# Will this change to a Trainium2 kernel pass its check?

The kernel runs 3 model parts in a row (whispe, codegen350, persimmon) on the 8 cores of one Trainium2 chip. It is written with Tile and Bass and kept as a source tree under src/, which a build step joins into one file. The check builds it, runs it in the instruction-level simulator with the race detector on, and compares the outputs with a reference. The source before the change passes.

## The change

~~~diff
--- a/src/persimmon/config.py
+++ b/src/persimmon/config.py
@@ -5,10 +5,11 @@
 PIECES = ((0, 512), (512, 512), (1024, 512), (1536, 256), (1792, 256))
 DOWN = (2, 3, 4, 5, 6, 7, 0, 1)
 STORES = ((0, 5),)
-WD = [(2, 0), (4, 0), (6, 0), (2, 1), (0, 0), (4, 1), (6, 1), (0, 1)] + [(k, n) for n in (2, 3) for k in (2, 4, 6, 0)]
+WD = [(2, 0), (4, 0), (6, 0), (2, 1), (0, 0), (4, 1), (6, 1), (0, 1)] + [(k, n) for n in (2, 3, 4) for k in (2, 4, 6, 0)]
 BLOCK = 5
 TILE0 = 20
-LOADS = [*(f"wu{c + 8 * f}" for c in range(8) for f in range(2)), *(f"wd{k}{n}" for k, n in WD), "bd"]
+UP = [f"wu{c + 8 * f}" for c in range(8) for f in range(2)]
+LOADS = [*UP[:6], "bd", *UP[6:], *(f"wd{k}{n}" for k, n in WD)]
 def load(name):
     return len(FIRST) + len(SECOND) + LOADS.index(name)
 
--- a/src/persimmon/ffn.py
+++ b/src/persimmon/ffn.py
@@ -27,7 +27,7 @@
 def wait_weights(K, n, T, half):
     if T == 0:
         for k in DOWN[4 * half : 4 * half + 4 : 2]:
-            K.pe.wait_ge(*landed(K, load(f"wd{k}{min(n, 3)}")))
+            K.pe.wait_ge(*landed(K, load(f"wd{k}{n}")))
 def down_first(K, n, T):
     if (n, T) == (0, 0):
         K.pe.wait_ge(K.sem.sq, 6)
--- a/src/persimmon/loads.py
+++ b/src/persimmon/loads.py
@@ -1,16 +1,16 @@
-from src.common.kit import quarter, row
+from src.common.kit import row
 from src.common.stream import gated
-from src.persimmon.config import WD
-BEHIND = {1: ["r_h0"], 6: ["r_h4"], 20: ["r_h5"]}
+from src.persimmon.config import PIECES, WD
+BEHIND = {1: ["r_h0"], 6: ["r_h4"], 21: ["r_h5"]}
 def loads(K):
     S, m, w = K.sem, K.mem, lambda n: K.ins["persimmon_" + n]
     wu = w("w_up").rearrange("(f p c) n -> p f c n", f=2, c=8)
     wd = w("w_down").rearrange("(k p) n -> p k n", p=128)
     gates = {0: [(S.fu, 8)], 2: [(S.q, 9), (S.tab, 1)], 4: [(S.q, 9)], 6: [(S.zp, 3)]}
-    out = [
-        *[(m.wu3[:, 8 * f + c], wu[:, f, c]) for c in range(8) for f in range(2)],
-        *[(m.wd3[:, k : k + 2, quarter(n, 512)], wd[:, k : k + 2, quarter(n, 512)], *gates[k]) for k, n in WD],
-        (m.bd3[:], row(w("b_down")), (S.dn, 12)),
-    ]
+    up = [(m.wu3[:, 8 * f + c], wu[:, f, c]) for c in range(8) for f in range(2)]
+    bias = (m.bd3[:], row(w("b_down")), (S.dn, 12))
+    cols = [slice(first, first + width) for first, width in PIECES]
+    down = [(m.wd3[:, k : k + 2, cols[n]], wd[:, k : k + 2, cols[n]], *gates[k]) for k, n in WD]
+    out = [*up[:6], bias, *up[6:], *down]
     return gated(K, out, BEHIND)
 
~~~

## Review

The diff moves the load of bd3 from last to seventh place, adds a fifth piece to WD, and shifts the BEHIND key 20 to 21. Its helper gated comes from src/common/stream.py. Where are gated, landed, LOADS, load and BEHIND defined and used across src/?

~~~text
$ grep -rnE 'gated|landed|LOADS|BEHIND|bd3|wd3|\bdn\b' src
src/schedule.py:6:from src.common.outputs import landed_rows, store
src/schedule.py:10:from src.persimmon.out import landed_on
src/schedule.py:29:        landed_rows(K, K.sp, folds, got)
src/schedule.py:36:    landed_on(K, K.dve, 0)
src/common/outputs.py:4:def landed_rows(K, eng, folds, got):
src/common/arena.py:18:A3, END_A3 = lay(BASE, ("wd3", [128, 8, 2048], BF))
src/common/arena.py:24:    ("relu3", [128, 4, 256], F32), ("bd3", [1, 2048], BF), ("brow", [128, 1024], BF),
src/common/arena.py:52:assert A3["wd3"][2] + 6 * 4096 <= A["wq1"][2]
src/common/stream.py:13:def gated(K, loads, behind):
src/common/stream.py:17:def landed(K, k):
src/common/ffn.py:29:        ins.then_inc(S.dn, 1)
src/common/ffn.py:35:    eng.wait_ge(S.dn, d + 1)
src/common/sems.py:8:    up ge dn ea ev
src/whispe/config.py:5:LOADS = "x0 x1 x2 x3 wq x4 x5 wk wv wo0 wo1 wo2 wo3 wu0 wu1 wd0 wd1 xq0 xq1 xq2 xq3".split()
src/whispe/config.py:7:    return LOADS.index(name)
src/whispe/norm_in.py:2:from src.common.stream import landed
src/whispe/norm_in.py:7:    K.dve.wait_ge(*landed(K, load(f"x{i}")))
src/whispe/ffn.py:2:from src.common.stream import landed
src/whispe/ffn.py:9:            K.pe.wait_ge(*landed(K, load("wu0")))
src/whispe/ffn.py:10:            K.pe.wait_ge(*landed(K, load("wu1")))
src/whispe/ffn.py:15:            K.act.wait_ge(K.sem.dn, 4)
src/whispe/ffn.py:24:        K.pe.wait_ge(*landed(K, load("wd0")))
src/whispe/ffn.py:32:            K.pe.wait_ge(*landed(K, load("wd1")))
src/whispe/qkv.py:2:from src.common.stream import landed
src/whispe/qkv.py:13:        K.pe.wait_ge(*landed(K, load(name)))
src/whispe/qkv.py:24:    K.pe.wait_ge(*landed(K, load("wv")))
src/whispe/oproj.py:5:from src.common.stream import landed
src/whispe/oproj.py:36:            K.dve.wait_ge(*landed(K, load(f"xq{j}")))
src/whispe/oproj.py:42:            K.pe.wait_ge(*landed(K, load(f"wo{s // 2}")))
src/persimmon/fuse.py:2:from src.common.stream import landed
src/persimmon/fuse.py:7:    K.act.wait_ge(*landed(K, load(f"wu{8 + c}")))
src/persimmon/fuse.py:13:    K.dve.wait_ge(*landed(K, load(f"wu{c}")))
src/persimmon/fuse.py:36:                    K.pe.wait_ge(*landed(K, load(f"wu{c}")))
src/persimmon/config.py:1:from src.codegen350.config import LOADS as SECOND
src/persimmon/config.py:2:from src.whispe.config import LOADS as FIRST
src/persimmon/config.py:11:LOADS = [*(f"wu{c + 8 * f}" for c in range(8) for f in range(2)), *(f"wd{k}{n}" for k, n in WD), "bd"]
src/persimmon/config.py:13:    return len(FIRST) + len(SECOND) + LOADS.index(name)
src/persimmon/order.py:3:from src.common.outputs import landed_rows
src/persimmon/order.py:25:            landed_rows(K, K.pool, (4,), K.sem.got10)
src/persimmon/ffn.py:4:from src.common.stream import landed
(65 lines in all)
~~~

The hits place gated and landed at src/common/stream.py lines 13 and 17, and bd3 beside relu3 in src/common/arena.py line 24. The list stopped at 40 of 65 lines. How does src/common/stream.py issue each load, apply a gate tuple and the behind table, and number the semaphore that landed waits on?

~~~text
$ cat -n src/common/stream.py | sed -n '1,40p'
1	from src.common.exchange import HERE
2	from src.common.sems import RING
3	def stream(K, first, loads, depth=RING):
4	    ring = K.sem.ring
5	    for k, (dst, src, *gates) in enumerate(loads, first):
6	        for gate in gates:
7	            K.sp.wait_ge(*gate)
8	        if k >= RING:
9	            K.sp.wait_ge(ring[k % RING], 16 * (k // RING))
10	        if k >= depth and depth < RING:
11	            K.sp.wait_ge(ring[(k - depth) % RING], 16 * ((k - depth) // RING + 1))
12	        K.sp.dma_start(out=dst, in_=src).then_inc(ring[k % RING], 16)
13	def gated(K, loads, behind):
14	    for at, arrivals in behind.items():
15	        loads[at] = (*loads[at], *((getattr(K.sem, name), HERE) for name in arrivals))
16	    return loads
17	def landed(K, k):
18	    return K.sem.ring[k % RING], 16 * (k // RING + 1)
19	def by_chunk(ap):
20	    return ap.rearrange("(p c) n -> p c n", c=8)
~~~

stream.py lines 6 to 12 issue loads in list order on K.sp; a gate is waited on just before its load, so the moved bd3 gate now holds back every later load. Hazards: a cycle through (S.dn, 12), bytes of bd3 written while an earlier tenant lives, wd3 columns of piece 4, BEHIND positions. In src/common/arena.py, which tiles share bd3's and wd3's bytes?

~~~text
$ cat -n src/common/arena.py | sed -n '1,62p'
1	from math import prod
2	from concourse import mybir
3	from src.common.kit import BF, F32
4	BASE, TOP = 16512, 229344
5	def lay(at, *rows):
6	    plan = {}
7	    for name, shape, dtype in rows:
8	        plan[name] = (shape, dtype, at)
9	        at += (prod(shape[1:]) * (4 if dtype == F32 else 2) + 31) // 32 * 32
10	    return plan, at
11	A, END_A = lay(
12	    BASE,
13	    ("x", [128, 6, 1024], BF), ("h1", [128, 8, 768], BF),
14	    ("wq1", [128, 8, 128], BF), ("wk1", [128, 8, 128], BF), ("wv1", [128, 8, 128], BF),
15	    ("bo1", [1, 1024], BF),
16	)
17	A2, _ = lay(BASE, ("tmp3", [128, 4, 1024], BF), ("wide", [128, 2, 4, 128], BF))
18	A3, END_A3 = lay(BASE, ("wd3", [128, 8, 2048], BF))
19	B, END_B = lay(END_A, ("wo1", [128, 8, 1024], BF), ("wu1", [128, 8, 512], BF), ("wd1", [128, 4, 1024], BF))
20	B2, END_B2 = lay(
21	    END_A,
22	    ("w3", [128, 8, 1024], BF),
23	    ("turn_q", [128, 2, 256], BF), ("turn_1", [128, 2, 256], F32), ("turn_2", [128, 2, 256], F32), ("turn_v", [128, 256], BF),
24	    ("relu3", [128, 4, 256], F32), ("bd3", [1, 2048], BF), ("brow", [128, 1024], BF),
25	)
26	C, END_C = lay(
27	    END_B,
28	    ("wq2", [128, 8, 128], BF), ("wk2", [128, 8, 128], BF), ("wv2", [128, 8, 128], BF),
29	    ("wo2", [128, 1024], BF), ("wu2", [128, 8, 512], BF), ("wd2", [128, 4, 1024], BF),
30	)
31	D, END_D = lay(END_C, ("wu3", [128, 16, 1024], BF))
32	E, END_E = lay(
33	    END_D,
34	    ("ident", [128, 128], BF), ("ones", [128, 128], BF), ("sel", [128, 2, 32], BF),
35	    ("quad", [128, 4, 32], F32), ("mask_qk", [128, 128], BF), ("mask_kq", [128, 128], BF),
36	    ("swap", [128, 128], BF), ("s16", [128, 16], F32), ("s32", [128, 32], F32), ("half", [128, 1], F32),
37	    ("veca", [128, 2, 8], BF), ("vecqk", [1, 256], BF), ("vecb", [12, 256], BF), ("vecp", [128, 2, 2, 8], BF), ("cola", [128, 2, 8], F32), ("colqk", [128, 2], F32), ("colb", [128, 4, 12], F32), ("colp", [128, 2, 2, 8], F32),
38	    ("bd12", [33, 1024], BF),
39	    ("vecq", [128, 256], BF), ("spread", [128, 128], BF), ("tableq", [128, 4, 256], BF),
40	    ("cos", [128, 512], BF), ("sin", [128, 512], BF), ("rcos", [128, 4, 16], BF), ("rsin", [128, 4, 16], BF),
41	    ("stat1", [128, 6, 2, 6], F32), ("mv1", [128, 6, 2], F32), ("rstd1", [128, 6], F32),
42	    ("qn", [128, 768], BF), ("kn", [128, 768], BF), ("qa", [128, 2, 768], BF), ("ka", [128, 2, 768], BF), ("v", [128, 6, 2, 65], BF),
43	    ("mcol", [128, 2, 4], BF), ("mpart", [128, 2, 2], BF), ("pT", [128, 4, 2, 256], BF), ("rsum", [128, 4], F32),
44	    ("mix", [128, 5, 2, 128], BF), ("mixT", [128, 2, 256], BF), ("mixg", [32, 3, 8, 128], BF), ("mixgT", [128, 2, 8, 32], BF), ("xq", [128, 3, 256], BF), ("z", [128, 3, 256], F32),
45	    ("stat", [128, 6, 6], F32), ("mv", [128, 6, 2], F32), ("var", [128, 6], F32), ("rstd", [128, 6], F32),
46	    ("cent", [128, 2, 256], F32), ("hq", [128, 2, 256], BF), ("hT", [128, 6, 256], BF),
47	    ("every", [128, 3, 8, 256], BF), ("hid", [128, 2, 4, 256], BF), ("part", [128, 2, 2, 1024], BF), ("pe", [128, 3, 2, 1024], BF),
48	    ("y", [128, 5, 256], BF), ("y3", [128, 5, 128], BF),
49	)
50	E1, _ = lay(E["mixg"][2], ("bcol", [128, 16, 32], BF), ("bup3", [128, 8], F32))
51	PRELUDE = ("s16", "s32")
52	assert A3["wd3"][2] + 6 * 4096 <= A["wq1"][2]
53	assert END_A3 <= END_A and END_B2 <= END_B and END_E <= TOP, (END_A3 - END_A, END_B2 - END_B, END_E - TOP)
54	class Arena:
55	    def __init__(self, nc, stack):
56	        stack.enter_context(nc.sbuf_tensor("arena", [128, TOP - BASE], mybir.dt.uint8))
57	        self.psum = stack.enter_context(nc.psum_tensor("banks", [128, 8 * 512], F32))
58	        self.placed = []
59	        for plan in (A, A2, A3, B, B2, C, D, E, E1):
60	            for name, (shape, dtype, at) in plan.items():
61	                t = nc.alloc_sbuf_tensor_at(name, shape, dtype, offset=at)
62	                setattr(self, name, t)
~~~

arena.py lines 13 to 28 put bd3 at END_A+26112 to END_A+30208, inside wd1 at END_A+24576 to END_A+32768 (16384+8192 before wd1). wd3 is laid at BASE over x and h1 and later tiles. Which lines increment or wait on dn, load bd3 or read it and brow, and use wd1 or wd3?

~~~text
$ grep -rnE 'S\.dn\b|sem\.dn\b|\bbd3\b|\bbrow\b|\bwd1\b|\bwd3\b|load\("bd"\)|r_h[045]\b' src
src/common/arena.py:18:A3, END_A3 = lay(BASE, ("wd3", [128, 8, 2048], BF))
src/common/arena.py:19:B, END_B = lay(END_A, ("wo1", [128, 8, 1024], BF), ("wu1", [128, 8, 512], BF), ("wd1", [128, 4, 1024], BF))
src/common/arena.py:24:    ("relu3", [128, 4, 256], F32), ("bd3", [1, 2048], BF), ("brow", [128, 1024], BF),
src/common/arena.py:52:assert A3["wd3"][2] + 6 * 4096 <= A["wq1"][2]
src/common/ffn.py:29:        ins.then_inc(S.dn, 1)
src/common/ffn.py:35:    eng.wait_ge(S.dn, d + 1)
src/common/sems.py:19:    r_h0 r_h1 r_h2 r_h3 r_h4 r_h5
src/whispe/config.py:5:LOADS = "x0 x1 x2 x3 wq x4 x5 wk wv wo0 wo1 wo2 wo3 wu0 wu1 wd0 wd1 xq0 xq1 xq2 xq3".split()
src/whispe/ffn.py:15:            K.act.wait_ge(K.sem.dn, 4)
src/whispe/ffn.py:19:    return [(K.mem.hid[:, b % 2, k, :], K.mem.wd1[:, k, :]) for k in range(4)]
src/whispe/ffn.py:32:            K.pe.wait_ge(*landed(K, load("wd1")))
src/whispe/loads.py:15:        *[(m.wd1[:, k : k + 2], wd[:, k : k + 2]) for k in (0, 2)],
src/persimmon/fuse.py:43:        K.act.copy(out=m.brow[:, 512 * n : 512 * n + 512], in_=m.bank(n)).then_inc(S.be, 1)
src/persimmon/fuse.py:48:        ins = K.pe.matmul(out[:, t : t + 1], lhsT=m.brow[:, 128 * t : 128 * t + 128], rhs=m.ones[:, 0:1], start=True, stop=True)
src/persimmon/ffn.py:24:        K.dve.wait_ge(S.dn, 20)
src/persimmon/ffn.py:37:    return [(hid(K)[:, k, :], K.mem.wd3[:, k, :]) for k in DOWN]
src/persimmon/loads.py:4:BEHIND = {1: ["r_h0"], 6: ["r_h4"], 20: ["r_h5"]}
src/persimmon/loads.py:12:        *[(m.wd3[:, k : k + 2, quarter(n, 512)], wd[:, k : k + 2, quarter(n, 512)], *gates[k]) for k, n in WD],
src/persimmon/loads.py:13:        (m.bd3[:], row(w("b_down")), (S.dn, 12)),
src/persimmon/out.py:14:        K.pe.wait_ge(*landed(K, load("bd")))
src/persimmon/out.py:18:        K.pe.matmul(out[rows_of(j)], lhsT=m.ones[0:1, 0:32], rhs=m.bd3[0:1, first + w * j : first + w * j + w], start=True, stop=False)
src/codegen350/config.py:7:LOADS = "wq wk wv wo wu0 wu1 wu2 wu3 wd0 wd1 wd2 wd3".split()
src/codegen350/ffn.py:15:    K.act.wait_ge(K.sem.dn, 12)
src/codegen350/ffn.py:35:        for name in ("wo", "wd0", "wd1", "wd2", "wd3"):
~~~

whispe/ffn.py line 19 pairs slices of hid and wd1, common/ffn.py lines 29 and 35 carry S.dn, and codegen350/ffn.py line 15 waits for 12 of dn. Nothing but bd3's own gate mentions dn 12 in persimmon loads. How does common/ffn.py count dn, and which matmul or copy raises it?

~~~text
$ cat -n src/common/ffn.py | sed -n '1,60p'
1	from src.common.exchange import deal_rows
2	from src.common.kit import ACT, halves_first
3	def slot_of(K, t):
4	    return K.mem.bank(t % 4 // 2)[:, 256 * (t % 2) : 256 * (t % 2) + 256]
5	def bank_of(K, d):
6	    return K.mem.bank(d - 14 if d in (14, 15) else 2 + d % 4)
7	def up(K, t, m, weight, chunks, rhs):
8	    S = K.sem
9	    if t >= 4 and t % 2 == 0:
10	        K.pe.wait_ge(S.ge, t - 2)
11	    for c in range(chunks):
12	        ins = K.pe.matmul(slot_of(K, t), lhsT=weight[:, c, 128 * m : 128 * m + 128], rhs=rhs(c), start=c == 0, stop=c == chunks - 1)
13	    ins.then_inc(S.up, 1)
14	def gelu(K, t, bias, hid):
15	    K.act.wait_ge(K.sem.up, t + 2 - t % 2)
16	    K.act.activation(out=halves_first(hid), in_=slot_of(K, t), func=ACT.Gelu_apprx_tanh, bias=bias).then_inc(K.sem.ge, 1)
17	def down(K, i, n, T, terms, start=True, stop=True, cols=None):
18	    S, d = K.sem, 4 * i + 2 * n + T
19	    first, width = cols or (512 * n, 512)
20	    e = d // 2
21	    if e >= 2 and start:
22	        K.pe.wait_ge((S.ea, S.ev)[T], e - 1)
23	    for k, (l, r) in enumerate(terms):
24	        ins = K.pe.matmul(
25	            bank_of(K, d)[:, 0:width], lhsT=l[:, 128 * T : 128 * T + 128], rhs=r[:, first : first + width],
26	            start=start and k == 0, stop=stop and k == len(terms) - 1,
27	        )
28	    if stop:
29	        ins.then_inc(S.dn, 1)
30	def keep(K, i, n, T, dst, sent=()):
31	    S, d = K.sem, 4 * i + 2 * n + T
32	    eng = (K.act, K.dve)[T]
33	    for gate in sent:
34	        eng.wait_ge(*gate)
35	    eng.wait_ge(S.dn, d + 1)
36	    (K.act.copy if T == 0 else K.dve.tensor_copy)(out=dst, in_=bank_of(K, d)[:, 0 : dst.shape[-1]]).then_inc((S.ea, S.ev)[T], 1)
37	def deal(K, i, n, dst, src, arrival, sent):
38	    S, e = K.sem, 2 * i + n
39	    K.pool.wait_ge(S.ea, e + 1)
40	    K.pool.wait_ge(S.ev, e + 1)
41	    deal_rows(K, dst, src, arrival, sent)
~~~

The grep of dn placed the common increment at common/ffn.py line 29, and persimmon/ffn.py line 24 waits for dn 20, lines 27 to 30 hold the wait of the changed hunk, and line 37 names wd3. Which columns of wd3 does each piece n read after wait_weights, and what stands before and after those matmuls?

~~~text
$ cat -n src/persimmon/ffn.py | sed -n '1,70p'
1	from src.common import ffn, quadnorm
2	from src.common.exchange import deal_rows
3	from src.common.kit import ACT, ALU, halves_first
4	from src.common.stream import landed
5	from src.persimmon.config import BLOCK, CHUNKS, DOWN, PIECES, TILE0, load
6	def hid(K):
7	    return K.mem.hid[:].rearrange("p b m t -> p (b m) t")
8	def up(K, m):
9	    if m == 0:
10	        K.pe.wait_ge(K.sem.fu, CHUNKS)
11	        K.pe.wait_ge(*quadnorm.arrived(K, 5))
12	    ffn.up(K, TILE0 + m, m, K.mem.w3, CHUNKS, lambda c: quadnorm.gathered(K, 2, c))
13	def relu(K, m):
14	    S, mem, t = K.sem, K.mem, TILE0 + m
15	    K.act.wait_ge(S.up, t + 2 - t % 2)
16	    if m == 0:
17	        K.act.wait_ge(S.bu, 1)
18	    if m >= 4:
19	        K.act.wait_ge(S.sq, m - 3)
20	    r = mem.relu3[:, m % 4, :]
21	    K.act.activation(out=r, in_=ffn.slot_of(K, t), func=ACT.Relu, bias=mem.bup3[:, m : m + 1]).then_inc(S.ge, 1)
22	    K.dve.wait_ge(S.ge, t + 1)
23	    if m == 0:
24	        K.dve.wait_ge(S.dn, 20)
25	    split = r.rearrange("q (s T p) -> q s T p", T=2, s=8)
26	    K.dve.tensor_tensor(out=halves_first(hid(K)[:, m, :]), in0=split, in1=split, op=ALU.mult).then_inc(S.sq, 1)
27	def wait_weights(K, n, T, half):
28	    if T == 0:
29	        for k in DOWN[4 * half : 4 * half + 4 : 2]:
30	            K.pe.wait_ge(*landed(K, load(f"wd{k}{min(n, 3)}")))
31	def down_first(K, n, T):
32	    if (n, T) == (0, 0):
33	        K.pe.wait_ge(K.sem.sq, 6)
34	    wait_weights(K, n, T, 0)
35	    ffn.down(K, BLOCK, n, T, terms(K)[:4], stop=False, cols=PIECES[n])
36	def terms(K):
37	    return [(hid(K)[:, k, :], K.mem.wd3[:, k, :]) for k in DOWN]
38	def down(K, n, T):
39	    S, mem = K.sem, K.mem
40	    if (n, T) == (0, 0):
41	        K.pe.wait_ge(S.sq, 8)
42	    wait_weights(K, n, T, 1)
43	    ffn.down(K, BLOCK, n, T, terms(K)[4:], start=False, cols=PIECES[n])
44	    part = mem.part[:].rearrange("p T a c -> p T (a c)")
45	    sent = [(S.sent_p0, 96), (S.sent_p1, 64)] if n == 0 else []
46	    cols = slice(PIECES[n][0], sum(PIECES[n]))
47	    ffn.keep(K, BLOCK, n, T, part[:, T, cols], sent)
48	    if T == 1:
49	        K.pool.wait_ge(S.ea, 2 * BLOCK + n + 1)
50	        K.pool.wait_ge(S.ev, 2 * BLOCK + n + 1)
51	        deal_rows(K, landing(K, n), part[:, :, cols], S.r_l[n], S.sent)
52	def landing(K, n):
53	    first, width = PIECES[n]
54	    if n == 4:
55	        return K.mem.pe[:, 0, :, 0:width]
56	    return K.mem.pe[:, 1:3].rearrange("q s T c -> q (s T c)").rearrange("q (n T c) -> q n T c", n=4, T=2)[:, n, :, 0:width]
~~~

common/ffn.py line 18 counts d=4i+2n+T and line 29 raises dn once per finished group, and persimmon/ffn.py lines 35 and 43 read per PIECES entry, while line 30, as printed before the change, waits for min(n, 3). The fuse.py lines from the first grep wait for wu loads on ACT, DVE and PE; bd3's gate now holds back those from wu3 on. What does the whole fusion need?

~~~text
$ cat -n src/persimmon/fuse.py | sed -n '1,60p'
1	from src.common.kit import ACT, ALU
2	from src.common.stream import landed
3	from src.persimmon.config import load
4	UP = 4
5	def upper(K, c):
6	    S, m = K.sem, K.mem
7	    K.act.wait_ge(*landed(K, load(f"wu{8 + c}")))
8	    if c >= 4:
9	        K.act.wait_ge(S.fu, c - 3)
10	    K.act.activation(out=m.tmp3[:, c % 4, :], in_=m.wu3[:, 8 + c, :], func=ACT.Copy, scale=m.colp[:, 0, 1, c : c + 1]).then_inc(S.fa, 1)
11	def lower(K, c):
12	    S, m = K.sem, K.mem
13	    K.dve.wait_ge(*landed(K, load(f"wu{c}")))
14	    if c == 0:
15	        K.dve.wait_ge(S.zp, 3)
16	    K.dve.wait_ge(S.fa, c + 1)
17	    g0 = m.colp[:, 0, 0, c : c + 1]
18	    K.dve.scalar_tensor_tensor(out=m.w3[:, c, :], in0=m.wu3[:, c, :], scalar=g0, in1=m.tmp3[:, c % 4, :], op0=ALU.mult, op1=ALU.add).then_inc(S.fu, 1)
19	def chunk(K, c):
20	    upper(K, c)
21	    lower(K, c)
22	def columns(K):
23	    m = K.mem
24	    src = m.colp[:, 1].rearrange("p f c -> p (f c)").unsqueeze(2).broadcast_to([128, 16, 32])
25	    K.dve.tensor_copy(out=m.bcol[:], in_=src).then_inc(K.sem.bc, 1)
26	def bias_rows(K):
27	    S, m = K.sem, K.mem
28	    K.pe.wait_ge(S.bc, 1)
29	    K.pe.wait_ge(S.ea, 8)
30	    K.pe.wait_ge(S.ev, 8)
31	    for n in range(2):
32	        for s in range(4):
33	            for g in range(4):
34	                c = 4 * s + g
35	                if n == 0:
36	                    K.pe.wait_ge(*landed(K, load(f"wu{c}")))
37	                ins = K.pe.matmul(
38	                    m.bank(n)[32 * g : 32 * g + 32], lhsT=m.bcol[:, c, :], rhs=m.wu3[:, c, 512 * n : 512 * n + 512], start=s == 0, stop=s == 3
39	                )
40	        ins.then_inc(S.br, 1)
41	    for n in range(2):
42	        K.act.wait_ge(S.br, n + 1)
43	        K.act.copy(out=m.brow[:, 512 * n : 512 * n + 512], in_=m.bank(n)).then_inc(S.be, 1)
44	def bias_sum(K):
45	    S, m, out = K.sem, K.mem, K.mem.bank(7)[:, 0:8]
46	    K.pe.wait_ge(S.be, 2)
47	    for t in range(8):
48	        ins = K.pe.matmul(out[:, t : t + 1], lhsT=m.brow[:, 128 * t : 128 * t + 128], rhs=m.ones[:, 0:1], start=True, stop=True)
49	    ins.then_inc(S.bs, 1)
50	    K.dve.wait_ge(S.bs, 1)
51	    up = m.colb[:, 2:4, UP : UP + 4].rearrange("p v r -> p r v")
52	    K.dve.scalar_tensor_tensor(
53	        out=m.bup3[:].rearrange("p (r v) -> p r v", v=2), in0=out.rearrange("p (r v) -> p r v", v=2), scalar=1.0 / 32, in1=up, op0=ALU.mult, op1=ALU.add
54	    ).then_inc(S.bu, 1)
~~~

fuse.py line 7 puts an ACT wait for wu8+c and line 13 a DVE wait for wu{c} before each chunk; with bd3 seventh, chunks 3 to 7 now need S.dn at 12, and lines 29 and 30 put ea and ev 8 before the PE reads. Where are chunk, upper, lower, bias_rows, the ffn steps and loads called, in which order?

~~~text
$ grep -rnE 'fuse\b|chunk\(|upper\(|lower\(|bias_rows|bias_sum|down\(|\bloads\(|stream\(|\bBLOCK|range\(3\)' src
src/schedule.py:19:    stream.stream(K, 0, first_loads.first_loads(K))
src/schedule.py:20:    whispe_weights = first_loads.loads(K)
src/schedule.py:21:    stream.stream(K, first.load("wo0"), whispe_weights[:2])
src/schedule.py:23:    stream.stream(K, first.load("wo2"), whispe_weights[2:])
src/schedule.py:24:    stream.stream(K, first.load("xq0"), first_loads.own_tokens(K))
src/schedule.py:25:    stream.stream(K, second.load("wq"), second_loads.loads(K))
src/schedule.py:26:    stream.stream(K, third.load("wu0"), third_loads.loads(K))
src/common/stream.py:3:def stream(K, first, loads, depth=RING):
src/common/stream.py:19:def by_chunk(ap):
src/common/ffn.py:17:def down(K, i, n, T, terms, start=True, stop=True, cols=None):
src/common/sems.py:33:        self.r_mix = [getattr(self, f"r_mix{b}") for b in range(3)]
src/whispe/config.py:3:BLOCKS, TILES, CHUNKS = 3, 6, 8
src/whispe/norm_in.py:44:def wait_chunk(K, b, c):
src/whispe/order.py:4:from src.persimmon import fuse
src/whispe/order.py:63:    for x in range(3):
src/whispe/order.py:129:            fuse.chunk(K, m // 2)
src/whispe/order.py:142:            fuse.columns(K)
src/whispe/order.py:155:            ffn.down(K, b, n, T)
src/whispe/ffn.py:26:        ffn.down(K, b, n, T, terms(K, b)[:2], stop=False)
src/whispe/ffn.py:27:def down(K, b, n, T):
src/whispe/ffn.py:33:    ffn.down(K, b, n, T, terms(K, b)[2:], start=False)
src/whispe/loads.py:7:    head = lambda t, n: (t[:], by_chunk(w(n)))
src/whispe/loads.py:9:def loads(K):
src/whispe/loads.py:11:    wo, wu, wd = w("w_o").rearrange("(s p) n -> p s n", s=8), by_chunk(w("w_up")), w("w_down").rearrange("(k p) n -> p k n", p=128)
src/whispe/qkv.py:18:            wait_chunk(K, b, c)
src/persimmon/fuse.py:5:def upper(K, c):
src/persimmon/fuse.py:11:def lower(K, c):
src/persimmon/fuse.py:19:def chunk(K, c):
src/persimmon/fuse.py:20:    upper(K, c)
src/persimmon/fuse.py:21:    lower(K, c)
src/persimmon/fuse.py:26:def bias_rows(K):
src/persimmon/fuse.py:44:def bias_sum(K):
src/persimmon/config.py:9:BLOCK = 5
src/persimmon/order.py:4:from src.persimmon import ffn, fuse, out
src/persimmon/order.py:8:    fuse.bias_sum(K)
src/persimmon/order.py:23:            ffn.down(K, n, T)
src/persimmon/ffn.py:5:from src.persimmon.config import BLOCK, CHUNKS, DOWN, PIECES, TILE0, load
src/persimmon/ffn.py:35:    ffn.down(K, BLOCK, n, T, terms(K)[:4], stop=False, cols=PIECES[n])
src/persimmon/ffn.py:38:def down(K, n, T):
src/persimmon/ffn.py:43:    ffn.down(K, BLOCK, n, T, terms(K)[4:], start=False, cols=PIECES[n])
(63 lines in all)
~~~

The stream calls in schedule.py lines 19 to 26 issue their loads on K.sp one after another, whispe first and Persimmon last, and whispe/order.py line 129 calls fuse.chunk(K, m // 2) inside the whispe ordering, line 155 ffn.down. In which order do the chunks, up and down steps of blocks 0 to 2 fall?

~~~text
$ cat -n src/whispe/order.py | sed -n '100,178p'
100	        (values, 15), (piece, 17),
101	        (values, 16), (values, 17), (mix, 2),
102	    ]
103	    for step, *what in steps:
104	        step(*what)
105	def blocks(K):
106	    K.pe.wait_ge(K.sem.tq4, 2)
107	    consts.warm(K, 8, 0)
108	    oproj.turn(K, 1)
109	    consts.warm(K, 4, 0)
110	    oproj.project(K, 1)
111	    consts.warm(K, 4, 0)
112	    for m in range(4):
113	        ffn.up(K, 0, m)
114	        if m == 0:
115	            quadnorm.combine(K, 1)
116	            oproj.finish(K, 1)
117	        if m == 2:
118	            oproj.turn(K, 2)
119	        if m == 3:
120	            oproj.project(K, 2)
121	    ffn.down_first(K, 0)
122	    quadnorm.combine(K, 2)
123	    oproj.finish(K, 2)
124	    pieces(K, 0)
125	    deal(K, 0)
126	    for m in range(4):
127	        ffn.up(K, 1, m)
128	        if m % 2:
129	            fuse.chunk(K, m // 2)
130	    tables.widen(K)
131	    ffn.down_first(K, 1)
132	    pieces(K, 1, range(1))
133	    out.add(K, 0)
134	    next_norm.read(K, 0)
135	    pieces(K, 1, range(1, 2))
136	    deal(K, 1)
137	    for m in range(4):
138	        ffn.up(K, 2, m)
139	        if m == 0:
140	            quadnorm.combine(K, 3)
141	            next_norm.finish(K, 0)
142	            fuse.columns(K)
143	        if m == 1:
144	            tables.turn(K)
145	    out.add(K, 1)
146	    next_norm.read(K, 1)
147	    ffn.down_first(K, 2)
148	    pieces(K, 2, range(1))
149	    quadnorm.combine(K, 4)
150	    next_norm.finish(K, 1)
151	    pieces(K, 2, range(1, 2))
152	def pieces(K, b, halves=range(2)):
153	    for n in halves:
154	        for T in range(2):
155	            ffn.down(K, b, n, T)
156	def deal(K, b):
157	    for n in range(2):
158	        ffn.deal(K, b, n)
~~~

whispe/order.py lines 112 to 151 show whispe's dn groups standing ahead with fuse chunks 0 and 1 at line 129, loads 0 to 3, before bd3's place; the later chunks were not shown. bd3's read comes from persimmon/out.py line 18. What guards that bias matmul, and did anything there lean on bd landing last?

~~~text
$ cat -n src/persimmon/out.py | sed -n '1,60p'
1	from src.common.exchange import HERE, PLACED, place_rows
2	from src.common.kit import quarter, rows_of
3	from src.common.stream import landed
4	from src.persimmon.config import PIECES, STORES, load
5	from src.persimmon.ffn import landing
6	from src.persimmon.norm import ROWS
7	def add(K, n):
8	    (first, width), S, m = PIECES[n], K.sem, K.mem
9	    w = width // 4
10	    out = m.bank(6 + n % 2)[:, 0:w]
11	    if n == 0:
12	        K.pe.wait_ge(S.yq, 5)
13	        K.pe.wait_ge(S.hs, 6)
14	        K.pe.wait_ge(*landed(K, load("bd")))
15	    if n >= 2:
16	        K.pe.wait_ge(S.y3, n - 1)
17	    for j in range(4):
18	        K.pe.matmul(out[rows_of(j)], lhsT=m.ones[0:1, 0:32], rhs=m.bd3[0:1, first + w * j : first + w * j + w], start=True, stop=False)
19	    for j in range(4):
20	        src, at = divmod((first + w * j) % 1024, 256)
21	        K.pe.matmul(out[rows_of(j)], lhsT=m.ident[:, rows_of(src)], rhs=m.y[:, ROWS, at : at + w], start=False, stop=False)
22	    K.pe.wait_ge(S.r_l[n], HERE)
23	    for T in range(2):
24	        for j in range(4):
25	            ins = K.pe.matmul(out[rows_of(j)], lhsT=m.sel[:, T, :], rhs=landing(K, n)[:, T, quarter(j, w)], start=False, stop=T == 1)
26	    ins.then_inc(S.f3, 1)
27	    K.act.wait_ge(S.f3, n + 1)
28	    K.act.copy(out=m.y3[:, n, 0:w], in_=out).then_inc(S.y3, 1)
29	def send(K, n):
30	    K.pool.wait_ge(K.sem.y3, n + 1)
31	    (first, width), g = PIECES[n], next(g for g, (_, end) in enumerate(STORES) if n < end)
32	    at = first - PIECES[STORES[g][0]][0]
33	    place_rows(K, K.y2[g][:, at : at + width], K.mem.y3[:, n, 0 : width // 4], K.sem.r_z[n])
34	def landed_on(K, eng, g):
35	    for n in range(*STORES[g]):
36	        eng.wait_ge(K.sem.r_z[n], PLACED)
37	    eng.nop().then_inc(K.sem.got2[g], 1)
~~~

persimmon/out.py line 14 waits for load bd before line 18 reads bd3, and line 22 waits r_l separately, so those lines lean on nothing landing last. Open: where chunks 2 to 7 and bias_rows stand, before or after the whispe groups that raise dn to 12. Does the codegen350 order call them, and after which steps?

~~~text
$ grep -rnE '^def |fuse|upper|lower|bias|range|blocks|finish|combine|ffn\.|out\.|oproj\.|qkv\.' src/codegen350/order.py
4:from src.persimmon import fuse
8:def layer(K):
10:    ffn.up(K, 0, 0)
11:    ffn.gelu(K, 0, 0)
12:    ffn.up(K, 0, 1)
13:    ffn.gelu(K, 0, 1)
17:    fuse.chunk(K, 2)
19:    before_out.send(K, 0)
20:    before_out.send(K, 1)
21:    ffn.up(K, 1, 0)
22:    ffn.gelu(K, 1, 0)
23:    fuse.upper(K, 3)
29:    ffn.up(K, 1, 1)
30:    ffn.gelu(K, 1, 1)
34:    fuse.lower(K, 3)
35:    ffn.hidden(K, 1, 0, 0)
36:    qkv.wait_heads(K)
39:    ffn.hidden(K, 1, 1, 0)
44:    ffn.hidden(K, 1, 0, 1)
47:    ffn.mixed(K, 1)
48:    fuse.chunk(K, 4)
49:    ffn.hidden(K, 1, 1, 1)
50:    ffn.turn_mix(K, 1)
52:    for n in range(2):
53:        for T in range(2):
54:            ffn.down(K, 1, n, T)
55:        ffn.deal(K, 1, n)
57:    before_out.add(K, 2)
58:    ffn.hidden(K, 0, 0, 0)
60:    fuse.chunk(K, 5)
61:    fuse.upper(K, 6)
62:    ffn.hidden(K, 0, 0, 1)
66:    before_out.send(K, 2)
67:    out.add(K, 1)
72:    quadnorm.combine(K, 5)
73:    next_norm.finish(K)
74:    ffn.mixed(K, 0)
75:    ffn.hidden(K, 0, 1, 0)
76:    fuse.lower(K, 6)
77:    fuse.chunk(K, 7)
(57 lines in all)
~~~

codegen350/order.py places chunk 2 at line 17, chunk 3 from line 23 and the rest after, in layer(K). In which order does src/schedule.py call the layers, and what follows the streams on SP?

~~~text
$ cat -n src/schedule.py | sed -n '1,60p'
1	from src.codegen350 import config as second
2	from src.codegen350 import loads as second_loads
3	from src.codegen350 import order as codegen350
4	from src.common import consts, quadnorm, stream, vectors
5	from src.common.exchange import SENT
6	from src.common.outputs import landed_rows, store
7	from src.persimmon import config as third
8	from src.persimmon import loads as third_loads
9	from src.persimmon import order as persimmon
10	from src.persimmon.out import landed_on
11	from src.whispe import config as first
12	from src.whispe import loads as first_loads
13	from src.whispe import order as whispe
14	def prelude(K):
15	    consts.first_vectors(K)
16	    consts.units(K)
17	    consts.masks(K)
18	def weights(K):
19	    stream.stream(K, 0, first_loads.first_loads(K))
20	    whispe_weights = first_loads.loads(K)
21	    stream.stream(K, first.load("wo0"), whispe_weights[:2])
22	    vectors.small_loads(K)
23	    stream.stream(K, first.load("wo2"), whispe_weights[2:])
24	    stream.stream(K, first.load("xq0"), first_loads.own_tokens(K))
25	    stream.stream(K, second.load("wq"), second_loads.loads(K))
26	    stream.stream(K, third.load("wu0"), third_loads.loads(K))
27	    K.sp.wait_ge(*quadnorm.arrived(K, 5))
28	    for folds, got in (((0, 1), K.sem.got0), ((2,), K.sem.got0b), ((3,), K.sem.got11)):
29	        landed_rows(K, K.sp, folds, got)
30	def finish(K):
31	    S = K.sem
32	    K.pool.wait_ge(S.sent, 15 * SENT)
33	    K.pool.wait_ge(S.sent_y, 10 * 8)
34	    K.pool.wait_ge(S.sent_p0, 6 * SENT)
35	    K.pool.wait_ge(S.sent_p1, 4 * SENT)
36	    landed_on(K, K.dve, 0)
37	    K.pool.nop().then_inc(S.fin, 1)
38	    K.act.nop().then_inc(S.fin, 1)
39	def layers(K):
40	    S, m = K.sem, K.mem
41	    prelude(K)
42	    done = {(S.got0, 1): [K.y0[:, :]], (S.got0b, 1): [K.y0b[:, :]], (S.got10, 1): [K.y1[0][:, :]], (S.got11, 1): [K.y1[1][:, :]], **{(S.got2[n], 1): [K.y2[n][:, :]] for n in range(1)}, (S.fin, 2): [*(t[:] for t in m.placed), m.psum[:]]}
43	    with K.tc.tile_critical(name="layers", done=done):
44	        weights(K)
45	        whispe.heads(K)
46	        whispe.rounds(K)
47	        whispe.blocks(K)
48	        codegen350.layer(K)
49	        persimmon.layer(K)
50	        finish(K)
51	    store(K)
~~~

schedule.py lines 47 to 49 issue whispe.blocks, then codegen350.layer, then persimmon.layer, and lines 27 to 29 put an arrival wait and the landed_rows calls behind the streams on SP; bd3's gate stands behind the earlier streams. Points left unread: the rest of persimmon/order.py and the value of RING. Does the check find any cycle, race or difference in the changed kernel?

## Verdict

1. The change loads bd3 seventh in the Persimmon stream, not last, and splits the final wd3 quarter into pieces 3 and 4.
2. Bytes: arena.py lines 19 to 24 put bd3 at END_A+26112 to END_A+30208, inside wd1. The gate (S.dn, 12) moves with the load. stream.py lines 6 to 12 wait before the DMA. Three whispe blocks give d up to 4*2+2*1+1=11, so dn 12 follows the last wd1 read.
3. Cycle, the heaviest risk: SP now stops at bd3, holding back wu3, wu11 and later loads. Before dn 12, whispe/order.py line 129 runs chunks 0 and 1, loads 0 to 3. Chunk 2 uses loads 4 and 5. Chunk 3 starts at codegen350/order.py line 23, and schedule.py lines 47 and 48 issue that layer after whispe.blocks. No cycle appears.
4. BEHIND: 6 stays directly ahead of wu3, now on bd3; wd00 moves from 20 to 21 with its key.
5. wd3: each piece keeps gates[k]. persimmon/ffn.py lines 30, 35 and 43 wait for and read the same PIECES entry, so the removed min is matched by the new loads.
6. bd3's read at out.py line 18 follows landed(bd) at line 14.
7. Open: RING's value and persimmon/order.py were not read; load takes its number from LOADS, landed turns that number into a ring semaphore and count, and the diff reorders LOADS and the issued list alike, so the risk is likely small. Result: passes.

Forecast: passes.

## The check

~~~text
tile_stack_whispe_codegen350_persimmon.py: 40 modules, 1528 lines
Relative error of output 0 in the simulator: 3.393e-03
Relative error of output 1 in the simulator: 4.819e-03
Relative error of output 2 in the simulator: 5.761e-03
1 passed
~~~

## What the pass rests on

The check passed, so the question is which guards carry that. The gate (S.dn, 12) on bd3 is the first candidate, as bd3 lies inside wd1. What other waits stand ahead of bd3 on SP: gates in the codegen350 loads, and r_h4, which sits on position 6?

~~~text
$ grep -rnE 'r_h[0-9]|gated\(|r_h\b|\(S\.[a-z0-9]+, [0-9]+\)|RING =' src
src/schedule.py:37:    K.pool.nop().then_inc(S.fin, 1)
src/schedule.py:38:    K.act.nop().then_inc(S.fin, 1)
src/schedule.py:42:    done = {(S.got0, 1): [K.y0[:, :]], (S.got0b, 1): [K.y0b[:, :]], (S.got10, 1): [K.y1[0][:, :]], (S.got11, 1): [K.y1[1][:, :]], **{(S.got2[n], 1): [K.y2[n][:, :]] for n in range(1)}, (S.fin, 2): [*(t[:] for t in m.placed), m.psum[:]]}
src/common/stream.py:13:def gated(K, loads, behind):
src/common/vectors.py:36:    K.pe.wait_ge(S.mx, 12)
src/common/vectors.py:38:        K.pe.matmul(m.bank(a)[:, 0:256], lhsT=m.spread[rows_of(a)][0:4], rhs=m.vecq[rows_of(a)][0:4], start=True, stop=True).then_inc(S.tp4, 1)
src/common/vectors.py:41:        K.act.copy(out=m.tableq[:, a : a + 2, :], in_=m.bank(a, 2).rearrange("p (a c) -> p a c", a=2)[:, :, 0:256]).then_inc(S.tq4, 1)
src/common/fold.py:19:    t.then_inc(S.fo, 1)
src/common/fold.py:23:    K.dve.tensor_tensor(out=m.y[:, f, :], in0=m.bank(6)[:, 0:256], in1=residual, op=ALU.add).then_inc(S.yq, 1)
src/common/fold.py:27:    K.act.copy(out=m.y[:, f, :], in_=m.bank(6)[:, 0:256]).then_inc(S.yq, 1)
src/common/quadnorm.py:10:    K.dve.scalar_tensor_tensor(out=mv[:, 1:2], in0=mv[:, 0:1], scalar=mv[:, 0:1], in1=mv[:, 1:2], op0=ALU.mult, op1=ALU.add).then_inc(S.cmb, 1)
src/common/quadnorm.py:15:    K.pe.matmul(chain_bank(K, q)[:, 256:258], lhsT=m.quad[:].rearrange("k j t -> k (j t)"), rhs=m.mv[:, q, :], start=True, stop=True).then_inc(S.cmo, 1)
src/common/quadnorm.py:22:    K.dve.tensor_scalar(out=var, in0=var, scalar1=-1.0, scalar2=EPS, op0=ALU.mult, op1=ALU.add).then_inc(S.vr, 1)
src/common/quadnorm.py:24:    K.pool.tensor_tensor(out=rstd, in0=var, in1=m.half[:], op=ALU.pow).then_inc(S.pw, 1)
src/common/quadnorm.py:31:        K.dve.scalar_tensor_tensor(out=out, in0=cent, scalar=rstd, in1=bias, op0=ALU.mult, op1=ALU.add).then_inc(S.hq, 1)
src/common/quadnorm.py:33:        K.dve.tensor_scalar(out=out, in0=src, scalar1=mom[:, 0:1], scalar2=rstd, op0=ALU.subtract, op1=ALU.mult).then_inc(S.hq, 1)
src/common/quadnorm.py:38:    K.dve.transpose(out=m.hT[:, q, :].rearrange("p (c t) -> p c t", c=8), in_=m.hq[:, q % 2, :].rearrange("p (i c) -> p c i", c=8)).then_inc(S.hs, 1)
src/common/quadnorm.py:40:    gather(K, m.every[:, q % 3], m.hT[:, q, :], S.r_h[q])
src/common/quadnorm.py:44:    return K.sem.r_h[q], HERE
src/common/ffn.py:13:    ins.then_inc(S.up, 1)
src/common/ffn.py:29:        ins.then_inc(S.dn, 1)
src/common/scores.py:14:                ins.then_inc(S.sc, 1)
src/common/scores.py:17:            K.pe.matmul(out[h][:, q0:top], lhsT=m.ident[:], rhs=m.mask_qk[:], start=False, stop=True).then_inc(S.sc, 1)
src/common/scores.py:23:    K.dve.tensor_reduce(out=m.mcol[:, r % 2, T::2], in_=both, axis=AX.X, op=ALU.max, negate=True).then_inc(S.mx, 2)
src/common/scores.py:30:    ins.then_inc(S.sc, 1)
src/common/scores.py:33:    K.dve.tensor_reduce(out=m.mcol[:, r % 2, i : i + 1], in_=out[:, 0 : A.keys], axis=AX.X, op=ALU.max, negate=True).then_inc(S.mx, 1)
src/common/scores.py:42:    ins.then_inc(S.mr, 1)
src/common/scores.py:45:    (K.dve.tensor_copy if on_dve else K.act.copy)(out=m.qa[64:65, :, block(b)], in_=out.rearrange("o (h q) -> o h q", h=2)).then_inc(S.mq, 1)
src/common/sems.py:1:RING = 8
src/common/sems.py:19:    r_h0 r_h1 r_h2 r_h3 r_h4 r_h5
src/common/sems.py:34:        self.r_h = [getattr(self, f"r_h{q}") for q in range(6)]
src/common/softmax.py:16:    ins.then_inc(S.s2, 1)
src/common/softmax.py:21:    K.act.activation(out=m.pT[:, n % 4, :, f:256], in_=both[:, :, f:256], func=ACT.Exp, scale=SCALE).then_inc(S.ex, 1)
src/common/softmax.py:29:            K.pe.wait_ge(S.mg, 4)
src/common/softmax.py:38:    ins.then_inc(S.av, 1)
src/common/softmax.py:43:    K.dve.reciprocal(out=m.rsum[:].unsqueeze(2), in_=rows[:, :, 64:65]).then_inc(S.rs, 1)
src/common/softmax.py:46:    K.dve.tensor_tensor(out=out, in0=rows[:, :, 0:64], in1=m.rsum[:].unsqueeze(2).broadcast_to([128, 4, 64]), op=ALU.mult).then_inc(S.mix, 1)
src/whispe/norm_in.py:12:    K.dve.tensor_scalar(out=rstd, in0=mv[:, 1:2], scalar1=EPS, scalar2=None, op0=ALU.add).then_inc(S.st, 1)
src/whispe/norm_in.py:14:    K.pool.tensor_tensor(out=rstd, in0=rstd, in1=m.half[:], op=ALU.pow).then_inc(S.pw1, 1)
src/whispe/norm_in.py:19:    K.dve.tensor_scalar(out=x, in0=x, scalar1=m.mv1[:, i, 0:1], scalar2=m.rstd1[:, i : i + 1], op0=ALU.subtract, op1=ALU.mult).then_inc(S.nrm, 1)
(120 lines in all)
~~~

sems.py line 1 gives RING as 8, and quadnorm.py lines 31 to 44 tie r_h[4] to DVE's norm steps; whispe/order.py puts finish(1) at line 150, ahead of the groups of line 151. The gates in codegen350 loads were not in the shown part. Which waits and tiles do the codegen350 loads name ahead of bd3 on SP?

~~~text
$ grep -rnE . src/codegen350/loads.py
1:from src.common.stream import by_chunk, gated
2:BEHIND = {8: ["r_mix0"]}
3:def loads(K):
4:    m, w = K.mem, lambda n: K.ins["codegen350_" + n]
5:    wu, wd = by_chunk(w("w_up")), w("w_down").rearrange("(k p) n -> p k n", p=128)
6:    out = [
7:        *[(t[:], by_chunk(w(n))) for t, n in ((m.wq2, "w_q"), (m.wk2, "w_k"), (m.wv2, "w_v"))],
8:        (m.wo2[:], w("w_o")[:, :]),
9:        *[(m.wu2[:, c : c + 2], wu[:, c : c + 2]) for c in range(0, 8, 2)],
10:        *[(m.wd2[:, k], wd[:, k]) for k in range(4)],
11:    ]
12:    return gated(K, out, BEHIND)
~~~

What remains is whether an unordered DMA write over a matmul read is named by order or only when the times meet.

~~~text
$ grep -rnE 'RaceCondition|race_detect|vector.?clock|happens.before' lib/concourse
(library or docs, not printed)
~~~

The codegen350 loads carry one arrival gate, r_mix0; whether order or time decides was not shown. The DVE steps of finish(1) on the way to r_h4 stand behind a wait for dn 10, by whispe/order.py lines 148 to 150. Does bd3 collide with the last wd1 reads once its (S.dn, 12) gate is taken away?

The gate (S.dn, 12) in src/persimmon/loads.py holds bd3's DMA until whispe's matmuls have read wd1, whose bytes END_A+24576 to END_A+32768 contain bd3's END_A+26112 to END_A+30208. Without it, SP still waits for r_h4, but whispe/order.py puts the send of that norm at line 150 and the last two down groups at line 151, so nothing read orders those wd1 reads before the write. The race detector should likely report the DMA to bd3 against a PE matmul reading wd1.

~~~diff
--- a/src/persimmon/loads.py
+++ b/src/persimmon/loads.py
@@ -8,7 +8,7 @@
     wd = w("w_down").rearrange("(k p) n -> p k n", p=128)
     gates = {0: [(S.fu, 8)], 2: [(S.q, 9), (S.tab, 1)], 4: [(S.q, 9)], 6: [(S.zp, 3)]}
     up = [(m.wu3[:, 8 * f + c], wu[:, f, c]) for c in range(8) for f in range(2)]
-    bias = (m.bd3[:], row(w("b_down")), (S.dn, 12))
+    bias = (m.bd3[:], row(w("b_down")))
     cols = [slice(first, first + width) for first, width in PIECES]
     down = [(m.wd3[:, k : k + 2, cols[n]], wd[:, k : k + 2, cols[n]], *gates[k]) for k, n in WD]
     out = [*up[:6], bias, *up[6:], *down]
~~~

The build should succeed and the run likely ends in a data race: RaceCondition between the DMA write of bd3 on SP's queue and a PE matmul of whispe's block 2 that reads wd1.

~~~text
tile_stack_whispe_codegen350_persimmon.py: 40 modules, 1528 lines
E   concourse.bass_interp.WorkerRaceCondition: Worker process crashed during simulation: 1 (exit code 1), 2 (exit code 1), 3 (exit code 1), 4 (exit code 1), 5 (exit code 1), 6 (exit code 1), 7 (exit code 1), 8 (exit code 1)
E   Worker 1 raised bass_rust.RaceCondition: Single-core race (core 0)
E   WRITE(timed_kernel/bd3_112) without proper synchronization with prior op READ(timed_kernel/wd1_105) which is PE instruction #755, but this WRITE is only synchronized with PE instructions through #752. The current op is SDMA packets on HWDGE queue of SP (qSPDynamicHW) engines 0 (#54 on engine 0).
E   Prior Instruction I-1779 :  PE Matmult out=[dt.float32@banks_set+2560:[[4096, 128], [1, 512]]] in=[dt.bfloat16@timed_kernel/wd1_105_set+2560:[[4096, 128], [1, 512]], dt.bfloat16@timed_kernel/hid_173_set+640:[[2048, 128], [1, 128]]] start_tensor_calc=False stop_tensor_calc=False tile_size=(128, 128) tile_position=(0, 0)  layer=timed_kernel
E   Current Instruction I-308 :  SP DMACopy wait:S[ring7]>=64 out=[dt.bfloat16@timed_kernel/bd3_112_set:[[2048, 1], [1, 2048]]] in=[dt.bfloat16@persimmon_b_down_set:[[2048, 1], [1, 2048]]] queue=qSPDynamicHW mode=Copy oob_is_err=True cce_op=AluOpType.bypass single_packet=False ant_dge_precooked=True  update:S[ring7]+=16 layer=timed_kernel
E   Prior READ AP: PhysicalAccessPattern(ap=[[4096, 128], [1, 512]], offset=2560, dtype=dt.bfloat16, dynamic_ap_info=None, memref='timed_kernel/wd1_105', memsetref='timed_kernel/wd1_105_set', shape_register=None, bass_ap=None)
E   Current WRITE AP: PhysicalAccessPattern(ap=[[2048, 1], [1, 2048]], offset=0, dtype=dt.bfloat16, dynamic_ap_info=None, memref='timed_kernel/bd3_112', memsetref='timed_kernel/bd3_112_set', shape_register=None, bass_ap=None)
E   Shadow view of prior READ:821
E   Shadow view of current WRITE:1095
E   Prior Instruction Traceback:
E     File "test_sim_stack_whispe_codegen350_persimmon.py", line 1161, in test_tile_stack_whispe_codegen350_persimmon
E       _rtest()
E     File "test_sim_stack_whispe_codegen350_persimmon.py", line 867, in test_tile_stack_whispe_codegen350_persimmon
E       _ret = tile_stack_whispe_codegen350_persimmon_kernel(tc, ins, outs)
E     File "src/main.py:26, in tile_stack_whispe_codegen350_persimmon_kernel
E       schedule__layers(K)
E     File "src/schedule.py:47, in schedule__layers
E       whispe_order__blocks(K)
E     File "src/whispe/order.py:151, in whispe_order__blocks
E       whispe_order__pieces(K, 2, range(1, 2))
E     File "src/whispe/order.py:155, in whispe_order__pieces
E       whispe_ffn__down(K, b, n, T)
E     File "src/whispe/ffn.py:33, in whispe_ffn__down
E       common_ffn__down(K, b, n, T, whispe_ffn__terms(K, b)[2:], start=False)
E     File "src/common/ffn.py:24, in common_ffn__down
E       ins = K.pe.matmul(
E   Current Instruction Traceback:
E     File "test_sim_stack_whispe_codegen350_persimmon.py", line 1161, in test_tile_stack_whispe_codegen350_persimmon
E       _rtest()
E     File "test_sim_stack_whispe_codegen350_persimmon.py", line 867, in test_tile_stack_whispe_codegen350_persimmon
E       _ret = tile_stack_whispe_codegen350_persimmon_kernel(tc, ins, outs)
E     File "src/main.py:26, in tile_stack_whispe_codegen350_persimmon_kernel
E       schedule__layers(K)
E     File "src/schedule.py:44, in schedule__layers
E       schedule__weights(K)
E     File "src/schedule.py:26, in schedule__weights
E       common_stream__stream(K, persimmon_config__load("wu0"), persimmon_loads__loads(K))
E     File "src/common/stream.py:12, in common_stream__stream
E       K.sp.dma_start(out=dst, in_=src).then_inc(ring[k % common_sems__RING], 16)
E   caused by RuntimeError: in instruction I-308: OpDebugInfo(OpDebugInfoData { op_name: None, tensorizer_id: None, filename: Some("tile_stack_whispe_codegen350_persimmon.py"), lineno: Some(241), bass_funcname: Some("common_stream__stream"), kernel_name: Some("test_tile_stack_whispe_codegen350_persimmon:timed_kernel"), 
E   (The other workers' errors are in this exception's `raised`, and on stderr.)
1 failed
~~~

## Why

In src/common/arena.py, bd3 lies inside the bytes of wd1. In src/persimmon/loads.py, the bd3 load keeps its gate (S.dn, 12) in its new seventh place, and src/common/stream.py puts that wait on SP before the DMA. When the gate was taken away, the run ended in RaceCondition: the bd3 write was synchronized with PE instructions only through #752, while #755, from src/whispe/order.py line 151, reads wd1. In the version that passed, the gate also holds back wu3 and the loads after it; chunk 3 first appears in codegen350.layer, issued after whispe.blocks. The runs do not isolate that placement, nor the new wd3 pieces and their waits. To carry away: with bd3 over wd1, the kernel passed with the dn gate on bd3's load, last or seventh, and raced in seventh place without it.

Read before the verdict: src/common/stream.py:1-40, src/common/arena.py:1-62, src/common/ffn.py:1-60, src/persimmon/ffn.py:1-70, src/persimmon/fuse.py:1-60, src/whispe/order.py:100-178, src/persimmon/out.py:1-60, src/schedule.py:1-60.
